# Will this change to a Trainium2 kernel pass its check?

The kernel runs 3 model parts in a row (granite350, mixerl, yuan) on the 8 cores of one Trainium2 chip. It is written with Tile and Bass and kept as a source tree under src/, which a build step joins into one file. The check builds it, runs it in the instruction-level simulator with the race detector on, and compares the outputs with a reference. The source before the change passes.

## The change

~~~diff
--- a/src/common/arena.py
+++ b/src/common/arena.py
@@ -2,7 +2,7 @@
 from src.common.isa import BANK, BF, F32, P
 CONSTS = {
     "ident": ((128,), BF), "mask": ((128,), BF), "mask_t": ((2, 128), BF), "ones": ((128,), F32), "neg": ((128,), F32),
-    "onesb": ((128,), BF), "negb": ((128,), BF), "half": ((8,), F32), "rows": ((128,), BF), "cols": ((36,), F32),
+    "onesb": ((128,), BF), "negb": ((128,), BF), "half": ((8,), F32), "rows": ((128,), BF), "cols": ((60,), F32),
 }
 GRANITE_W = {"g_wo": ((8, 128), BF), "g_wgu": ((8, 512), BF), "g_wd": ((2, 1024), BF)}
 MIXER_W = {"m_wtu": ((3, 512), BF), "m_wtd": ((4, 384), BF), "m_wup": ((8, 512), BF), "m_wdn": ((4, 1024), BF), "m_vec": ((5, 128), BF)}
@@ -17,7 +17,7 @@
     "g_nm": ((2,), BF), "g_p": ((8, 2, 128), BF), "g_rs": ((2,), F32), "g_mixn": ((128,), BF),
 }
 GRANITE_FFN = {
-    "g_xs": ((8, 128), BF), "g_mix": ((8, 128), BF), "g_mixg": ((3, 8, 128), BF), "g_x1n": ((8, 128), F32), "g_x1b": ((128,), BF),
+    "g_xs": ((8, 128), BF), "g_mix": ((8, 128), BF), "g_mixg": ((3, 8, 128), BF), "g_x1n": ((8, 128), F32), "g_x1b": ((2, 128), BF),
     "g_junk1": ((8, 128), BF), "g_x1": ((8, 65), F32), "g_x1g": ((3, 8, 65), F32), "g_hr": ((8,), F32), "g_cc": ((8,), F32),
     "g_th": ((256,), F32), "g_tmp": ((256,), F32), "g_hid": ((256,), BF), "g_hidt": ((2, 128), BF),
 }
--- a/src/common/columns.py
+++ b/src/common/columns.py
@@ -1,13 +1,15 @@
 from src.common.isa import BF
-ROWS = {"g_a": 0, "g_m": 8, "b_tu": 9, "b_td": 13, "b_up": 16, "y_g": 20}
-COUNT = 36
-def turn(k, bank, at):
+ROWS = {"g_a": 0, "g_m": 32, "b_tu": 33, "b_td": 37, "b_up": 40, "y_g": 44}
+GROUPS = [(0, 8), (32, 60)]
+COUNT = 60
+def turn(k, g, bank, at):
     nc, m = k.nc, k.t
     pe, act, dve, pool = at
-    turned = bank[:].bitcast(BF)[:, 0:COUNT]
-    nc.tensor.transpose(turned, m.rows[0:COUNT, :], m.ident[0:COUNT, 0:COUNT]).then_inc(k.pe, 1)
+    a, b = GROUPS[g]
+    turned = bank[:].bitcast(BF)[:, 0 : b - a]
+    nc.tensor.transpose(turned, m.rows[a:b, :], m.ident[a:b, a:b]).then_inc(k.pe, 1)
     nc.vector.wait_ge(k.pe, pe + 1)
-    nc.vector.tensor_copy(m.cols[:], turned).then_inc(k.dve, 1)
+    nc.vector.tensor_copy(m.cols[:, a:b], turned).then_inc(k.dve, 1)
     return pe + 1, act, dve + 1, pool
 def col(k, name, i=0):
     return k.t.cols[:, ROWS[name] + i : ROWS[name] + i + 1]
--- a/src/common/parts.py
+++ b/src/common/parts.py
@@ -1,6 +1,7 @@
 from src.common import exchange, pe as group
 from src.common.isa import P
 SLOTS, PIECES = 3, 15
+GRANITE, MIXER, YUAN = (0, 1, 2, 3, 4, 8, 9, 10), (5, 6, 7), (11, 12, 13, 14)
 def spread(k, q, at, banks, left):
     nc, s = k.nc, q % SLOTS
     pe, act, dve, pool = at
--- a/src/granite350/ffn.py
+++ b/src/granite350/ffn.py
@@ -44,7 +44,7 @@
     for half, b in enumerate(banks):
         nc.tensor.wait_ge(*left["bank", b])
         group.product(nc, k.banks[b][:], [(m.g_hidt[:, j], m.g_wd[:, j, half * 512 : half * 512 + 512]) for j in range(2)]).then_inc(k.pe, 1)
-    at = parts.spread(k, t, (pe + 2, act, dve, pool), banks, left)
+    at = parts.spread(k, parts.GRANITE[t], (pe + 2, act, dve, pool), banks, left)
     if t + SLOTS < TILES:
         nc.gpsimd.wait_ge(*left["x1 read", t])
         exchange.credit(k, k.x1_ok[s])
--- a/src/granite350/finish.py
+++ b/src/granite350/finish.py
@@ -4,13 +4,13 @@
 from src.granite350.config import RESIDUAL
 def add(k, t, at, left):
     nc, m = k.nc, k.t
-    pe, act, dve, pool = parts.collect(k, t, at, GATE[0], left)
+    pe, act, dve, pool = parts.collect(k, parts.GRANITE[t], at, GATE[0], left)
     nc.vector.wait_ge(k.pe, pe)
     nc.vector.scalar_tensor_tensor(out=m.g_y[:, t], in0=k.banks[GATE[0]][:, 0:P], scalar=RESIDUAL, in1=m.g_x1n[:, t], op0=A.mult, op1=A.add).then_inc(k.dve, 1)
     left["y0", t] = left["bank", GATE[0]] = (k.dve, dve + 1)
     nc.gpsimd.wait_ge(k.dve, dve + 1)
     to, slot, landed = (m.g_yall0, t, k.y0_in[0]) if t < 3 else (m.g_yall1, t - 3, k.y0_in[1])
     exchange.gather(k, to[:, slot], m.g_y[:, t], landed)
-    parts.release(k, t, left)
+    parts.release(k, parts.GRANITE[t], left)
     return pe, act, dve + 1, pool
 
--- a/src/granite350/output.py
+++ b/src/granite350/output.py
@@ -25,7 +25,7 @@
     nc.vector.wait_ge(k.pe, pe + 1)
     nc.vector.scalar_tensor_tensor(out=m.g_x1n[:, t], in0=b, scalar=RESIDUAL, in1=m.g_xs[:, t], op0=A.mult, op1=A.add).then_inc(k.dve, 1)
     nc.vector.wait_ge(k.dve, dve + 1)
-    nc.vector.tensor_copy(m.g_x1b[:], m.g_x1n[:, t]).then_inc(k.dve, 1)
+    nc.vector.tensor_copy(m.g_x1b[:, t % 2], m.g_x1n[:, t]).then_inc(k.dve, 1)
     nc.scalar.wait_ge(k.dve, dve + 1)
     stat = m.g_x1[:, t, 64:65]
     nc.scalar.activation(out=m.g_junk1[:, t], in_=m.g_x1n[:, t], func=F.Square, scale=2.0**-4, accum_out=stat).then_inc(k.act, 1)
@@ -38,7 +38,8 @@
     b = k.banks[GATE[1]][:].bitcast(BF)[:, 0:P]
     nc.tensor.wait_ge(*left["x1", t])
     nc.tensor.wait_ge(*left["bank", GATE[1]])
-    group.turn(nc, b, [m.g_x1b[:]], m.ident).then_inc(k.pe, 1)
+    group.turn(nc, b, [m.g_x1b[:, t % 2]], m.ident).then_inc(k.pe, 1)
+    nc.scalar.wait_ge(*left["columns"])
     nc.scalar.wait_ge(k.pe, pe + 1)
     nc.scalar.activation(out=m.g_x1[:, t, 0:64].bitcast(BF), in_=b, func=F.Copy, scale=columns.col(k, "g_m")).then_inc(k.act, 1)
     left["bank", GATE[1]] = (k.act, act + 1)
--- a/src/granite350/plan.py
+++ b/src/granite350/plan.py
@@ -7,8 +7,9 @@
     "granite350_w_gate": (None, ALL), "granite350_w_up": (None, ALL), "granite350_w_down": (ALL, None), "granite350_g_m": (ALL,),
 }
 FIRST = 0
-LOAD = {"xs": 1, "rows": 2, "wqkv": 3, "rows of others": 7, "cs": 9, "wo": 15, "wgu": 18, "wd": 22}
+LOAD = {"xs": 1, "rows": 2, "wqkv": 3, "cs": 9, "wo": 15, "wgu": 18, "wd": 22}
 X = [0, 6, 8, 16, 17, 20, 21, 23]
+ROWS_OF_OTHERS = [7, 11, 12, 13, 14]
 STATS = [(0, 3), (3, 8)]
 COUNT = 24
 def loads(k):
--- a/src/granite350/prepare.py
+++ b/src/granite350/prepare.py
@@ -2,14 +2,14 @@
 from src.common.arena import PEAKS
 from src.common.isa import A
 from src.common.stream import RING
-from src.granite350.plan import LOAD
+from src.granite350.plan import LOAD, ROWS_OF_OTHERS
 def fold(k, at, left):
     nc, m = k.nc, k.t
     nc.tensor.wait_ge(*left["ident"])
-    for n in (2, 7, 11, 12, 13, 14):
-        nc.tensor.wait_ge(k.ring[n % RING], 16 * (n // RING + 1))
-    pe, act, dve, pool = columns.turn(k, k.banks[PEAKS], at)
-    left["columns"] = left["bank", PEAKS] = (k.dve, dve)
+    n = LOAD["rows"]
+    nc.tensor.wait_ge(k.ring[n % RING], 16 * (n // RING + 1))
+    pe, act, dve, pool = columns.turn(k, 0, k.banks[PEAKS], at)
+    left["bank", PEAKS] = (k.dve, dve)
     for n in range(LOAD["wqkv"], LOAD["wqkv"] + 3):
         nc.vector.wait_ge(k.ring[n % RING], 16 * (n // RING + 1))
     nc.vector.wait_ge(k.dve, dve)
@@ -17,4 +17,12 @@
         nc.vector.tensor_scalar(out=m.g_wqkv[:, c], in0=m.g_wqkv[:, c], scalar1=columns.col(k, "g_a", c), scalar2=None, op0=A.mult).then_inc(k.dve, 1)
     left["w_qkv"] = (k.dve, dve + 8)
     return pe, act, dve + 8, pool
+def others(k, at, left):
+    nc = k.nc
+    for n in ROWS_OF_OTHERS:
+        nc.tensor.wait_ge(k.ring[n % RING], 16 * (n // RING + 1))
+    nc.tensor.wait_ge(*left["bank", PEAKS])
+    at = columns.turn(k, 1, k.banks[PEAKS], at)
+    left["columns"] = left["bank", PEAKS] = (k.dve, at[2])
+    return at
 
--- a/src/mixerl/channels.py
+++ b/src/mixerl/channels.py
@@ -2,7 +2,7 @@
 from src.common.arena import HIDDEN, MIXED_UP
 from src.common.isa import A, BF, F, P
 from src.common.stream import RING
-from src.mixerl.config import FIRST_PIECE, TILES
+from src.mixerl.config import TILES
 from src.mixerl.plan import LOAD
 def hand_out(k, at, left):
     nc, m = k.nc, k.t
@@ -54,5 +54,5 @@
                 nc.tensor.wait_ge(*left["hid", j])
             mm = nc.tensor.matmul(k.banks[b][:], lhsT=m.m_hid[:, j, i * P : i * P + P], rhs=m.m_wdn[:, j, half * 512 : half * 512 + 512], start=j == 0, stop=j == 3)
         mm.then_inc(k.pe, 1)
-    return parts.spread(k, FIRST_PIECE + i, (pe + 2, act, dve, pool), banks, left)
+    return parts.spread(k, parts.MIXER[i], (pe + 2, act, dve, pool), banks, left)
 
--- a/src/mixerl/config.py
+++ b/src/mixerl/config.py
@@ -1,4 +1,3 @@
 TOKENS, TILES = 384, 3
 EPS = 1e-6
-FIRST_PIECE = 8
 
--- a/src/mixerl/finish.py
+++ b/src/mixerl/finish.py
@@ -1,11 +1,10 @@
 from src.common import exchange, parts, pe as group
 from src.common.arena import HIDDEN, MIXED_UP
 from src.common.isa import A, BF, F, P
-from src.mixerl.config import FIRST_PIECE
 def add(k, i, at, left):
     nc, m = k.nc, k.t
     bank = MIXED_UP[i % 2]
-    pe, act, dve, pool = parts.collect(k, FIRST_PIECE + i, at, bank, left)
+    pe, act, dve, pool = parts.collect(k, parts.MIXER[i], at, bank, left)
     nc.vector.wait_ge(*left["x2 + b"])
     nc.vector.wait_ge(k.pe, pe)
     nc.vector.tensor_tensor(out=m.m_y[:, i], in0=k.banks[bank][:, 0:P], in1=m.m_x2[:, i], op=A.add).then_inc(k.dve, 1)
@@ -14,7 +13,7 @@
 def send(k, i, at, left):
     k.nc.gpsimd.wait_ge(*left["y1", i])
     exchange.gather(k, k.t.m_yall[:, i], k.t.m_y[:, i], k.y1_in)
-    parts.release(k, FIRST_PIECE + i, left)
+    parts.release(k, parts.MIXER[i], left)
     return at
 def hand_over(k, i, at, left):
     nc, m = k.nc, k.t
--- /dev/null
+++ b/src/order.py
@@ -0,0 +1,23 @@
+ORDER = [
+    ("consts",), ("turn", 0), ("prepare",), ("squares", 0), ("scales", 0), ("turn", 1), ("project", 0), ("others",), ("squares", 1), ("project", 1),
+    ("split", 0), ("peak", 0, 0), ("split", 1), ("turn", 2), ("scales", 1), ("row", 0), ("turn", 3), ("peak", 1, 0), ("project", 2), ("weights", 0),
+    ("norm", 0), ("row", 1), ("split", 2), ("project", 3), ("mix", 0), ("peak", 2, 0), ("send", 0), ("weights", 1), ("norm", 1), ("split", 3),
+    ("peak", 2, 1), ("turn", 4), ("mix", 1), ("turn", 5), ("send", 1), ("row", 2), ("resid", 0), ("project", 4), ("rturn", 0), ("peak", 3, 0),
+    ("weights", 2), ("norm", 2), ("peak", 3, 1), ("resid", 1), ("project", 5), ("row", 3), ("rturn", 1), ("mix", 2), ("split", 4), ("gate", 0),
+    ("turn", 6), ("peak", 4, 0), ("weights", 3), ("peak", 4, 1), ("norm", 3), ("hturn", 0), ("send", 2), ("split", 5), ("peak", 4, 2), ("resid", 2),
+    ("down", 0), ("peak", 4, 3), ("rturn", 2), ("mix", 3), ("row", 4), ("gate", 1), ("peak", 5, 0), ("fold", 0), ("project", 6), ("hturn", 1),
+    ("peak", 5, 1), ("weights", 4), ("split", 6), ("norm", 4), ("peak", 5, 2), ("down", 1), ("peak", 5, 3), ("mix", 4), ("turn", 7), ("row", 5),
+    ("gate", 2), ("peak", 6, 0), ("project", 7), ("fold", 1), ("send", 3), ("hturn", 2), ("peak", 6, 1), ("send", 4), ("weights", 5), ("add", 1),
+    ("peak", 6, 2), ("down", 2), ("peak", 6, 3), ("split", 7), ("row", 6), ("norm", 5), ("add", 0), ("peak", 7, 0), ("resid", 3), ("mix", 5),
+    ("peak", 7, 1), ("resid", 4), ("rturn", 3), ("peak", 7, 2), ("mstat", 0, 1), ("add", 2), ("peak", 7, 3), ("mstat", 0, 0), ("mstat", 0, 2),
+    ("send", 5), ("weights", 6), ("row", 7), ("norm", 6), ("gate", 3), ("mcenter", 0), ("mix", 6), ("mscale", 0), ("weights", 7), ("send", 6),
+    ("rturn", 4), ("hturn", 3), ("mup",), ("norm", 7), ("mix", 7), ("resid", 5), ("down", 3), ("mdn", 0), ("mdn", 1), ("mstat", 1, 0), ("mdn", 2),
+    ("send", 7), ("mstat", 1, 1), ("mstat", 1, 2), ("gate", 4), ("hturn", 4), ("mcenter", 1), ("add", 3), ("mscale", 1), ("rturn", 5), ("resid", 6),
+    ("mout",), ("resid", 7), ("down", 4), ("gate", 5), ("rturn", 6), ("hturn", 5), ("fold", 2), ("rturn", 7), ("add", 4), ("fold", 3), ("fold", 4),
+    ("mcup", 2), ("mcup", 3), ("fold", 5), ("mcup", 0), ("mcup", 1), ("mcdn", 0), ("mcdn", 1), ("gate", 6), ("mbias",), ("madd", 0), ("fold", 6),
+    ("msend", 0), ("down", 5), ("madd", 1), ("mhand", 0), ("hturn", 6), ("mcdn", 2), ("msend", 1), ("down", 6), ("mhand", 1), ("gate", 7),
+    ("hturn", 7), ("madd", 2), ("msend", 2), ("down", 7), ("add", 6), ("add", 5), ("fold", 7), ("add", 7), ("yscale", 0), ("ygate", 0, 0),
+    ("ygate", 0, 1), ("yhid", 0, 0), ("yhid", 0, 1), ("yscale", 1), ("ygate", 1, 1), ("yturn", 0), ("ygate", 1, 0), ("yhid", 1, 1), ("yhid", 1, 0),
+    ("ydn", 0, 0), ("yturn", 1), ("ydn", 0, 1), ("ydn", 1, 0), ("yadd", 0, 0), ("ydn", 1, 1), ("yadd", 0, 1), ("yadd", 1, 0), ("yadd", 1, 1),
+]
+
--- a/src/schedule.py
+++ b/src/schedule.py
@@ -1,9 +1,10 @@
-from src.common import consts, exchange, stream
+from src import order
+from src.common import consts, stream
 from src.granite350 import attend, ffn, finish as granite_finish, front, output, plan as granite_plan, prepare, scales
 from src.mixerl import channels, finish as mixer_finish, norm, plan as mixer_plan, tokens
 from src.yuan import down, fold, gate, plan as yuan_plan
 STEPS = {
-    "consts": consts.emit, "prepare": prepare.fold, "squares": scales.squares, "scales": scales.scales, "turn": front.turn, "project": front.project, "split": front.split,
+    "consts": consts.emit, "prepare": prepare.fold, "others": prepare.others, "squares": scales.squares, "scales": scales.scales, "turn": front.turn, "project": front.project, "split": front.split,
     "peak": attend.peak, "row": attend.row, "weights": attend.weights, "norm": attend.norm, "mix": attend.mix, "send": output.send_mix,
     "resid": output.residual, "rturn": output.turn, "gate": ffn.gate, "hturn": ffn.turn, "down": ffn.down, "add": granite_finish.add,
     "mstat": norm.stats, "mcenter": norm.center, "mscale": norm.scale, "mup": tokens.up, "mdn": tokens.down,
@@ -11,28 +12,6 @@
     "mhand": mixer_finish.hand_over, "msend": mixer_finish.send,
     "fold": fold.fold, "yscale": gate.scales, "ygate": gate.gate, "yhid": gate.hidden, "yturn": gate.turn, "ydn": down.down, "yadd": down.add,
 }
-def front_of(t):
-    return [("project", t), ("split", t), *[("peak", t, j) for j in range(len(attend.jobs(t)))], ("row", t), ("weights", t), ("norm", t), ("mix", t), ("send", t)]
-ORDER = [("consts",), ("squares", 0), ("turn", 0), ("prepare",), ("squares", 1), ("scales", 0), ("turn", 1), ("scales", 1)]
-for _t in range(8):
-    ORDER += [*front_of(_t), ("fold", _t)]
-    if _t < 6:
-        ORDER += [("turn", _t + 2)]
-    if _t > 1:
-        ORDER += [("resid", _t - 2), ("rturn", _t - 2)]
-    if _t > 3:
-        ORDER += [("gate", _t - 4), ("hturn", _t - 4), ("down", _t - 4)]
-    if _t > 4:
-        ORDER += [("add", _t - 5)]
-ORDER += [("mstat", 0, 0), ("mstat", 0, 1), ("mstat", 0, 2), ("mcenter", 0), ("mscale", 0), ("mup",), ("mdn", 0), ("mdn", 1), ("mdn", 2)]
-ORDER += [("mstat", 1, 0), ("mstat", 1, 1), ("mstat", 1, 2), ("mcenter", 1), ("mscale", 1), ("mout",), ("mbias",)]
-ORDER += [("resid", 6), ("rturn", 6), ("gate", 4), ("hturn", 4), ("down", 4), ("mcup", 0), ("resid", 7), ("rturn", 7), ("add", 3)]
-for _t in range(5, 8):
-    ORDER += [("gate", _t), ("hturn", _t), ("down", _t), ("mcup", _t - 4), ("add", _t - 1)]
-ORDER += [("add", 7), ("mcdn", 0), ("mcdn", 1), ("mcdn", 2)]
-ORDER += [("madd", 0), ("mhand", 0), ("madd", 1), ("mhand", 1), ("msend", 0), ("msend", 1), ("madd", 2), ("msend", 2)]
-ORDER += [("yscale", 0), ("yscale", 1), ("ygate", 0, 0), ("yhid", 0, 0), ("ygate", 0, 1), ("yhid", 0, 1), ("ygate", 1, 0), ("yhid", 1, 0), ("yturn", 0)]
-ORDER += [("ygate", 1, 1), ("yhid", 1, 1), ("ydn", 0, 0), ("ydn", 0, 1), ("yturn", 1), ("yadd", 0, 0), ("ydn", 1, 0), ("yadd", 0, 1), ("ydn", 1, 1), ("yadd", 1, 0), ("yadd", 1, 1)]
 def run(k):
     stream.issue(k, granite_plan.loads(k), granite_plan.FIRST)
     stream.issue(k, mixer_plan.loads(k), mixer_plan.FIRST)
@@ -40,7 +19,7 @@
     left["yuan loads"] = yuan_plan.loads(k)
     stream.issue(k, left["yuan loads"][0:8], yuan_plan.FIRST)
     at = (0, 0, 0, 0)
-    for what, *args in ORDER:
+    for what, *args in order.ORDER:
         at = STEPS[what](k, *args, at, left)
     return at
 
--- a/src/yuan/config.py
+++ b/src/yuan/config.py
@@ -2,5 +2,4 @@
 EPS = 1e-6
 HIDDEN = 688
 BLOCKS = [(j * 128, min(128, 688 - j * 128)) for j in range(6)]
-FIRST_PIECE = 11
 
--- a/src/yuan/down.py
+++ b/src/yuan/down.py
@@ -1,7 +1,7 @@
 from src.common import exchange, parts, pe as group
 from src.common.isa import A, P
 from src.common.stream import RING
-from src.yuan.config import BLOCKS, FIRST_PIECE
+from src.yuan.config import BLOCKS
 from src.yuan.plan import LOAD
 def down(k, i, h, at, left):
     nc, m = k.nc, k.t
@@ -14,10 +14,10 @@
         cols = slice(h * 1024 + q * 512, h * 1024 + q * 512 + 512)
         nc.tensor.wait_ge(*left["bank", b])
         group.product(nc, k.banks[b][:], [(m.y_hidt[0:n, i, j], m.y_wd[0:n, j, cols]) for j, (_, n) in enumerate(BLOCKS)]).then_inc(k.pe, 1)
-    return parts.spread(k, FIRST_PIECE + 2 * i + h, (pe + 2, act, dve, pool), banks, left)
+    return parts.spread(k, parts.YUAN[2 * i + h], (pe + 2, act, dve, pool), banks, left)
 def add(k, i, h, at, left):
     nc, m = k.nc, k.t
-    q, bank = FIRST_PIECE + 2 * i + h, 4 * i + 1 + h
+    q, bank = parts.YUAN[2 * i + h], 4 * i + 1 + h
     pe, act, dve, pool = parts.collect(k, q, at, bank, left)
     nc.vector.wait_ge(k.pe, pe)
     nc.vector.tensor_tensor(out=m.y_y[:, i, h], in0=k.banks[bank][:, 0:P], in1=m.m_y[:, i], op=A.add).then_inc(k.dve, 1)
--- a/src/yuan/gate.py
+++ b/src/yuan/gate.py
@@ -30,7 +30,8 @@
     nc, m = k.nc, k.t
     pe, act, dve, pool = at
     b = k.banks[4 * i][:].bitcast(BF)
-    nc.tensor.wait_ge(*left["y hidden", i, 1])
+    for h in range(2):
+        nc.tensor.wait_ge(*left["y hidden", i, h])
     group.turn(nc, b, [m.y_hid[:, i, a : a + n] for a, n in BLOCKS], m.ident).then_inc(k.pe, 1)
     nc.scalar.wait_ge(k.pe, pe + 1)
     nc.scalar.copy(m.y_hidt[:, i, 0:5].rearrange("p j n -> p (j n)"), b[:, 0:640]).then_inc(k.act, 1)
~~~

## Review

The diff replaces the generated order by a fixed list, renumbers parts pieces, splits the column turn into two groups and doubles g_x1b. Where are cols, rows and g_x1b placed, which tiles share their bytes, and which banks carry the names PEAKS, GATE, HIDDEN and MIXED_UP?

~~~text
$ cat -n src/common/arena.py | sed -n '1,64p'
1	from types import SimpleNamespace
2	from src.common.isa import BANK, BF, F32, P
3	CONSTS = {
4	    "ident": ((128,), BF), "mask": ((128,), BF), "mask_t": ((2, 128), BF), "ones": ((128,), F32), "neg": ((128,), F32),
5	    "onesb": ((128,), BF), "negb": ((128,), BF), "half": ((8,), F32), "rows": ((128,), BF), "cols": ((36,), F32),
6	}
7	GRANITE_W = {"g_wo": ((8, 128), BF), "g_wgu": ((8, 512), BF), "g_wd": ((2, 1024), BF)}
8	MIXER_W = {"m_wtu": ((3, 512), BF), "m_wtd": ((4, 384), BF), "m_wup": ((8, 512), BF), "m_wdn": ((4, 1024), BF), "m_vec": ((5, 128), BF)}
9	YUAN_W = {"y_w": ((8, 1376), BF), "y_wd": ((6, 2048), BF), "y_stage": ((2, 1376), BF), "y_fold": ((2, 688), F32)}
10	KEPT = {
11	    "m_bs": ((2, 3, 6), F32), "m_bg": ((2, 3, 8, 6), F32), "g_yall0": ((3, 8, 128), BF), "g_yall1": ((5, 8, 128), BF),
12	    "g_y": ((8, 128), BF), "m_y": ((3, 128), BF), "part": ((3, 1024), BF), "parts": ((3, 8, 128), BF),
13	}
14	GRANITE_FRONT = {
15	    "g_x": ((8, 1024), BF), "g_wqkv": ((8, 256), BF), "g_cs": ((8, 2, 32), BF),     "g_rstd": ((8,), F32), "g_junk": ((8, 128), BF), "g_xt": ((2, 8, 128), BF), "g_ss": ((8,), F32), "g_ssg0": ((8, 3), F32), "g_ssg1": ((8, 5), F32), "g_csr": ((2, 32), F32), "g_t1": ((3, 2, 32), F32), "g_t2": ((3, 2, 32), F32),
16	    "g_qk": ((2, 192), BF), "g_q": ((8, 2, 128), BF), "g_k": ((1024,), BF), "g_v": ((8, 66), BF), "g_nmx": ((2, 2), F32),
17	    "g_nm": ((2,), BF), "g_p": ((8, 2, 128), BF), "g_rs": ((2,), F32), "g_mixn": ((128,), BF),
18	}
19	GRANITE_FFN = {
20	    "g_xs": ((8, 128), BF), "g_mix": ((8, 128), BF), "g_mixg": ((3, 8, 128), BF), "g_x1n": ((8, 128), F32), "g_x1b": ((128,), BF),
21	    "g_junk1": ((8, 128), BF), "g_x1": ((8, 65), F32), "g_x1g": ((3, 8, 65), F32), "g_hr": ((8,), F32), "g_cc": ((8,), F32),
22	    "g_th": ((256,), F32), "g_tmp": ((256,), F32), "g_hid": ((256,), BF), "g_hidt": ((2, 128), BF),
23	}
24	MIXER = {
25	    "m_mv": ((3, 2), F32), "m_rs": ((3,), F32), "m_h": ((3, 128), F32), "m_hb": ((3, 128), BF),
26	    "m_u": ((4, 128), BF), "m_x2": ((3, 128), F32), "m_h2t": ((384,), BF), "m_h2g": ((8, 384), BF), "m_hid": ((4, 384), BF),
27	    "m_yall": ((3, 8, 128), BF), "m_junk": ((2, 128), BF), "y_t": ((130,), F32), "y_g": ((8, 130), F32),
28	}
29	YUAN = {
30	    "y_hr": ((2,), F32), "y_cc": ((2,), F32), "y_th": ((2, 688), F32), "y_tmp": ((2, 688), F32), "y_hid": ((2, 688), BF),
31	    "y_hidt": ((2, 6, 128), BF), "y_y": ((2, 2, 128), BF), "y_yall0": ((2, 8, 128), BF), "y_yall1": ((2, 8, 128), BF),
32	}
33	LAYOUT = [
34	    ("consts", CONSTS, None), ("granite_w", GRANITE_W, None), ("mixer_w", MIXER_W, None), ("yuan_w", YUAN_W, None), ("kept", KEPT, None),
35	    ("front", GRANITE_FRONT, None), ("ffn", GRANITE_FFN, None), ("mixer", MIXER, "front"), ("yuan", YUAN, "ffn"),
36	]
37	SIZE = {BF: 2, F32: 4}
38	FRONT, PEAKS, WEIGHTS, MIXED, GATE = (0, 1), 2, (3, 4), 5, (6, 7)
39	HIDDEN, MIXED_UP = (0, 1, 2, 3), (4, 5)
40	def bytes_of(shape, dtype):
41	    n = SIZE[dtype]
42	    for d in shape:
43	        n *= d
44	    return (n + 31) // 32 * 32
45	def offsets():
46	    base, end, out = {}, 0, {}
47	    for region, tensors, on in LAYOUT:
48	        at = base[region] = end if on is None else base[on]
49	        for name, (shape, dtype) in tensors.items():
50	            out[name] = at
51	            at += bytes_of(shape, dtype)
52	        end = max(end, at)
53	    return out, end
54	def slab_of(nc):
55	    return nc.sbuf_tensor("slab", [P, offsets()[1] // 4], F32)
56	def open_slab(nc):
57	    table, size = offsets()
58	    start = nc.sbuf_base - size
59	    assert start % 32 == 0
60	    return SimpleNamespace(
61	        **{name: nc.alloc_sbuf_tensor_at(name, [P, *shape], dtype, offset=start + table[name])
62	           for _, tensors, _ in LAYOUT for name, (shape, dtype) in tensors.items()})
63	def open_banks(nc):
64	    return [nc.alloc_psum_tensor(f"bank{i}", [P, BANK], F32) for i in range(8)]
~~~

Line 35 of arena.py puts mixer on front and yuan on ffn; PEAKS is bank 2, GATE banks 6 and 7, HIDDEN 0 to 3, MIXED_UP 4 and 5. Hazards: mixer tiles over live front tiles, three parts slots under new piece numbers, banks reused early, column groups read before their turn, g_x1b slots, count-based waits. How do spread, collect and release use slots and semaphores?

~~~text
$ cat -n src/common/parts.py | sed -n '1,29p'
1	from src.common import exchange, pe as group
2	from src.common.isa import P
3	SLOTS, PIECES = 3, 15
4	def spread(k, q, at, banks, left):
5	    nc, s = k.nc, q % SLOTS
6	    pe, act, dve, pool = at
7	    if q >= SLOTS:
8	        nc.vector.wait_ge(k.parts_ok[s], exchange.CREDIT * (q // SLOTS))
9	        nc.scalar.wait_ge(k.parts_ok[s], exchange.CREDIT * (q // SLOTS))
10	    nc.vector.wait_ge(k.pe, pe - 1)
11	    nc.vector.tensor_copy(k.t.part[:, s, 0:512], k.banks[banks[0]][:]).then_inc(k.dve, 1)
12	    nc.scalar.wait_ge(k.pe, pe)
13	    nc.scalar.copy(k.t.part[:, s, 512:1024], k.banks[banks[1]][:]).then_inc(k.act, 1)
14	    left["bank", banks[0]], left["bank", banks[1]] = (k.dve, dve + 1), (k.act, act + 1)
15	    nc.gpsimd.wait_ge(k.dve, dve + 1)
16	    nc.gpsimd.wait_ge(k.act, act + 1)
17	    exchange.scatter(k, k.t.parts[:, s], k.t.part[:, s], k.parts_in[s])
18	    return pe, act + 1, dve + 1, pool
19	def collect(k, q, at, bank, left):
20	    nc, s = k.nc, q % SLOTS
21	    nc.tensor.wait_ge(k.parts_in[s], exchange.PIECE * (q // SLOTS + 1))
22	    nc.tensor.wait_ge(*left["bank", bank])
23	    group.total(nc, k.banks[bank][:, 0:P], k.t.parts[:, s], k.t.ident).then_inc(k.pe, 1)
24	    left["parts read", q] = (k.pe, at[0] + 1)
25	    return at[0] + 1, at[1], at[2], at[3]
26	def release(k, q, left):
27	    if q + SLOTS < PIECES:
28	        k.nc.gpsimd.wait_ge(*left["parts read", q])
29	        exchange.credit(k, k.parts_ok[q % SLOTS])
~~~

parts.py lines 7 to 29 wait by slot q % 3 and count q // 3, with credits sent from release. The new order hands each slot its pieces in rising order, with each release listed before the next spread of that slot. What do gate, turn and down in ffn.py read, write and wait for, and do any counts assume a step order?

~~~text
$ cat -n src/granite350/ffn.py | sed -n '1,51p'
1	from src.common import exchange, parts, pe as group, rms, swiglu
2	from src.common.arena import GATE
3	from src.common.isa import BF, P
4	from src.common.stream import RING
5	from src.granite350.config import EPS, HIDDEN, SLOTS, TILES
6	from src.granite350.plan import LOAD
7	def gate(k, t, at, left):
8	    nc, m, s = k.nc, k.t, t % SLOTS
9	    pe = at[0]
10	    g, u = (k.banks[b][:, 0:HIDDEN] for b in GATE)
11	    landed = (k.x1_in[s], exchange.PIECE * (t // SLOTS + 1))
12	    half_r, scale = m.g_hr[:, t : t + 1], m.g_cc[:, t : t + 1]
13	    at = rms.gate_scales(k, at, m.g_x1g[:, s, :, 64:65].rearrange("p r o -> p (r o)"), half_r, scale, EPS, landed)
14	    x = [m.g_x1g[:, s, r, 0:64].bitcast(BF) for r in range(8)]
15	    for n in (LOAD["wgu"], LOAD["wgu"] + 1):
16	        nc.tensor.wait_ge(k.ring[n % RING], 16 * (n // RING + 1))
17	    nc.tensor.wait_ge(*landed)
18	    for b, bank, c in ((g, GATE[0], 0), (u, GATE[1], HIDDEN)):
19	        nc.tensor.wait_ge(*left["bank", bank])
20	        group.product(nc, b, [(x[r], m.g_wgu[:, r, c : c + HIDDEN]) for r in range(8)]).then_inc(k.pe, 1)
21	    at = swiglu.activate(k, (pe + 2, *at[1:]), g, u, half_r, scale, m.g_th[:], m.g_tmp[:], m.g_hid[:], (at[3] - 1, at[3], pe + 1, pe + 2))
22	    left["hidden", t] = (k.dve, at[2])
23	    left["bank", GATE[0]] = left["bank", GATE[1]] = (k.dve, at[2])
24	    left["x1 read", t] = (k.pe, pe + 2)
25	    return at
26	def turn(k, t, at, left):
27	    nc, m = k.nc, k.t
28	    pe, act, dve, pool = at
29	    b = k.banks[GATE[0]][:].bitcast(BF)[:, 0:HIDDEN]
30	    nc.tensor.wait_ge(*left["hidden", t])
31	    nc.tensor.wait_ge(*left["bank", GATE[0]])
32	    group.turn(nc, b, [m.g_hid[:, j * P : j * P + P] for j in range(2)], m.ident).then_inc(k.pe, 1)
33	    nc.scalar.wait_ge(k.pe, pe + 1)
34	    nc.scalar.copy(m.g_hidt[:].rearrange("p j n -> p (j n)"), b).then_inc(k.act, 1)
35	    left["turned", t] = left["bank", GATE[0]] = (k.act, act + 1)
36	    return pe + 1, act + 1, dve, pool
37	def down(k, t, at, left):
38	    nc, m, s = k.nc, k.t, t % SLOTS
39	    pe, act, dve, pool = at
40	    n = LOAD["wd"]
41	    nc.tensor.wait_ge(k.ring[n % RING], 16 * (n // RING + 1))
42	    nc.tensor.wait_ge(*left["turned", t])
43	    banks = GATE[1], GATE[0]
44	    for half, b in enumerate(banks):
45	        nc.tensor.wait_ge(*left["bank", b])
46	        group.product(nc, k.banks[b][:], [(m.g_hidt[:, j], m.g_wd[:, j, half * 512 : half * 512 + 512]) for j in range(2)]).then_inc(k.pe, 1)
47	    at = parts.spread(k, t, (pe + 2, act, dve, pool), banks, left)
48	    if t + SLOTS < TILES:
49	        nc.gpsimd.wait_ge(*left["x1 read", t])
50	        exchange.credit(k, k.x1_ok[s])
51	    return at
~~~

The schedule text in the diff shows steps resid, rturn and send bound to output.py. How are g_x1b, g_mixg, g_x1g and their credits ordered there?

~~~text
$ cat -n src/granite350/output.py | sed -n '1,52p'
1	from src.common import columns, exchange, pe as group
2	from src.common.arena import GATE
3	from src.common.isa import A, BF, F, P
4	from src.common.stream import RING
5	from src.granite350.config import RESIDUAL, SLOTS, TILES
6	from src.granite350.plan import LOAD
7	def send_mix(k, t, at, left):
8	    nc, m, s = k.nc, k.t, t % SLOTS
9	    nc.gpsimd.wait_ge(*left["mix", t])
10	    if t >= SLOTS:
11	        nc.gpsimd.wait_ge(k.mix_ok[s], exchange.CREDIT * (t // SLOTS))
12	    exchange.gather(k, m.g_mixg[:, s], m.g_mix[:, t], k.mix_in[s])
13	    return at
14	def residual(k, t, at, left):
15	    nc, m, s = k.nc, k.t, t % SLOTS
16	    pe, act, dve, pool = at
17	    b = k.banks[GATE[0]][:, 0:P]
18	    n = LOAD["wo"]
19	    nc.tensor.wait_ge(k.ring[n % RING], 16 * (n // RING + 1))
20	    nc.tensor.wait_ge(k.mix_in[s], exchange.PIECE * (t // SLOTS + 1))
21	    nc.tensor.wait_ge(*left["bank", GATE[0]])
22	    group.product(nc, b, [(m.g_mixg[:, s, r], m.g_wo[:, r]) for r in range(8)]).then_inc(k.pe, 1)
23	    n = LOAD["xs"]
24	    nc.vector.wait_ge(k.ring[n % RING], 16 * (n // RING + 1))
25	    nc.vector.wait_ge(k.pe, pe + 1)
26	    nc.vector.scalar_tensor_tensor(out=m.g_x1n[:, t], in0=b, scalar=RESIDUAL, in1=m.g_xs[:, t], op0=A.mult, op1=A.add).then_inc(k.dve, 1)
27	    nc.vector.wait_ge(k.dve, dve + 1)
28	    nc.vector.tensor_copy(m.g_x1b[:], m.g_x1n[:, t]).then_inc(k.dve, 1)
29	    nc.scalar.wait_ge(k.dve, dve + 1)
30	    stat = m.g_x1[:, t, 64:65]
31	    nc.scalar.activation(out=m.g_junk1[:, t], in_=m.g_x1n[:, t], func=F.Square, scale=2.0**-4, accum_out=stat).then_inc(k.act, 1)
32	    left["bank", GATE[0]] = (k.dve, dve + 1)
33	    left["x1", t], left["mix read", t] = (k.dve, dve + 2), (k.pe, pe + 1)
34	    return pe + 1, act + 1, dve + 2, pool
35	def turn(k, t, at, left):
36	    nc, m, s = k.nc, k.t, t % SLOTS
37	    pe, act, dve, pool = at
38	    b = k.banks[GATE[1]][:].bitcast(BF)[:, 0:P]
39	    nc.tensor.wait_ge(*left["x1", t])
40	    nc.tensor.wait_ge(*left["bank", GATE[1]])
41	    group.turn(nc, b, [m.g_x1b[:]], m.ident).then_inc(k.pe, 1)
42	    nc.scalar.wait_ge(k.pe, pe + 1)
43	    nc.scalar.activation(out=m.g_x1[:, t, 0:64].bitcast(BF), in_=b, func=F.Copy, scale=columns.col(k, "g_m")).then_inc(k.act, 1)
44	    left["bank", GATE[1]] = (k.act, act + 1)
45	    nc.gpsimd.wait_ge(k.act, act + 1)
46	    if t >= SLOTS:
47	        nc.gpsimd.wait_ge(k.x1_ok[s], exchange.CREDIT * (t // SLOTS))
48	    exchange.gather(k, m.g_x1g[:, s], m.g_x1[:, t], k.x1_in[s])
49	    if t + SLOTS < TILES:
50	        nc.gpsimd.wait_ge(*left["mix read", t])
51	        exchange.credit(k, k.mix_ok[s])
52	    return pe + 1, act + 1, dve, pool
~~~

The schedule text in the diff shows peak, row, weights, norm and mix bound to attend.py. Which tiles and banks do these steps share between token tiles, and which waits guard them?

~~~text
$ cat -n src/granite350/attend.py | sed -n '1,80p'
1	from src.common import pe as group
2	from src.common.arena import MIXED, PEAKS, WEIGHTS
3	from src.common.isa import A, BF, F, P, X
4	from src.granite350.config import SCALE
5	def jobs(t):
6	    n = (t + 1) * P
7	    return [(0, 2, 0, n)] if t < 2 else [(h, h + 1, a, min(a + 512, n)) for h in range(2) for a in range(0, n, 512)]
8	def peak(k, t, j, at, left):
9	    nc, m = k.nc, k.t
10	    pe, act, dve, pool = at
11	    bank = k.banks[PEAKS]
12	    h0, h1, a, b = jobs(t)[j]
13	    w = b - a
14	    nc.tensor.wait_ge(*left["qk", t])
15	    nc.tensor.wait_ge(*left["bank", PEAKS])
16	    for h in range(h0, h1):
17	        s = bank[:, (h - h0) * w : (h - h0) * w + w]
18	        mm = nc.tensor.matmul(s, lhsT=m.g_q[0:64, t, h], rhs=m.g_k[0:64, a:b], start=True, stop=b <= t * P)
19	        if b > t * P:
20	            mm = nc.tensor.matmul(s[:, w - P : w], lhsT=m.ident[:], rhs=m.mask[:], start=False, stop=True)
21	    mm.then_inc(k.pe, 1)
22	    to = m.g_nm[:, h0:h1] if t < 4 else m.g_nmx[:, h0, a // 512 : a // 512 + 1]
23	    nc.vector.wait_ge(k.pe, pe + 1)
24	    nc.vector.tensor_reduce(out=to, in_=bank[:, 0 : (h1 - h0) * w].rearrange("p (h n) -> p h n", n=w), axis=X, op=A.max, negate=True).then_inc(k.dve, 1)
25	    dve += 1
26	    if t >= 4 and j == 3:
27	        nc.vector.wait_ge(k.dve, dve)
28	        nc.vector.tensor_tensor(out=m.g_nm[:], in0=m.g_nmx[:, :, 0], in1=m.g_nmx[:, :, 1], op=A.min).then_inc(k.dve, 1)
29	        dve += 1
30	    left["bank", PEAKS] = (k.dve, dve)
31	    return pe + 1, act, dve, pool
32	def row(k, t, at, left):
33	    nc, m = k.nc, k.t
34	    pe, act, dve, pool = at
35	    bank = k.banks[PEAKS]
36	    nc.tensor.wait_ge(*left["bank", PEAKS])
37	    for h in range(2):
38	        mm = nc.tensor.matmul(bank[64:65, h * P : h * P + P], lhsT=m.g_nm[:, h : h + 1], rhs=m.ident[:], start=True, stop=True)
39	    mm.then_inc(k.pe, 1)
40	    nc.scalar.wait_ge(k.pe, pe + 1)
41	    nc.scalar.copy(m.g_q[64:65, t].rearrange("p h n -> p (h n)"), bank[64:65, 0:256]).then_inc(k.act, 1)
42	    left["row", t] = left["bank", PEAKS] = (k.act, act + 1)
43	    return pe + 1, act + 1, dve, pool
44	def weights(k, t, at, left):
45	    nc, m = k.nc, k.t
46	    pe, act, dve, pool = at
47	    pv = k.banks[MIXED]
48	    pairs = (t + 2) // 2
49	    nc.tensor.wait_ge(*left["row", t])
50	    for p in range(pairs + 1):
51	        if p < pairs:
52	            keys = range(2 * p, min(2 * p + 2, t + 1))
53	            s = k.banks[WEIGHTS[p % 2]]
54	            nc.tensor.wait_ge(*left["bank", WEIGHTS[p % 2]])
55	            for j in keys:
56	                c = (j % 2) * 256
57	                mm = nc.tensor.matmul(s[:, c : c + 256], lhsT=m.g_k[0:65, j * P : j * P + P], rhs=m.g_q[0:65, t].rearrange("p h n -> p (h n)"), start=True, stop=j < t)
58	                if j == t:
59	                    mm = nc.tensor.matmul(s[:, c : c + 256], lhsT=m.ident[:], rhs=m.mask_t[:].rearrange("p h n -> p (h n)"), start=False, stop=True)
60	            mm.then_inc(k.pe, 1)
61	            nc.scalar.wait_ge(k.pe, pe + 1 + p)
62	            nc.scalar.activation(out=m.g_p[:, keys[0] : keys[-1] + 1].rearrange("p j h n -> p (j h n)"), in_=s[:, 0 : len(keys) * 256], func=F.Exp, scale=SCALE).then_inc(k.act, 1)
63	            left["bank", WEIGHTS[p % 2]] = (k.act, act + 1 + p)
64	        if p > 0:
65	            if p == 1:
66	                nc.tensor.wait_ge(*left["v", t])
67	                nc.tensor.wait_ge(*left["bank", MIXED])
68	            nc.tensor.wait_ge(k.act, act + p)
69	            for j in range(2 * p - 2, min(2 * p, t + 1)):
70	                for h in range(2):
71	                    mm = nc.tensor.matmul(pv[:, h * 128 : h * 128 + 65], lhsT=m.g_p[:, j, h], rhs=m.g_v[:, j, 0:65], start=j + h == 0, stop=(j, h) == (t, 1))
72	    mm.then_inc(k.pe, 1)
73	    left["mixed", t] = (k.pe, pe + pairs + 1)
74	    return pe + pairs + 1, act + pairs, dve, pool
75	def norm(k, t, at, left):
76	    nc, m = k.nc, k.t
77	    pe, act, dve, pool = at
78	    both = k.banks[MIXED][:, 0:256].rearrange("p (h n) -> p h n", h=2)
79	    nc.vector.wait_ge(*left["mixed", t])
80	    nc.vector.reciprocal(m.g_rs[:], both[:, :, 64:65].rearrange("p h o -> p (h o)")).then_inc(k.dve, 1)
~~~

The schedule text in the diff shows turn, project and split bound to front.py. Which banks and slots do these steps use, and which waits guard them?

~~~text
$ cat -n src/granite350/front.py | sed -n '1,64p'
1	from src.common import pe as group
2	from src.common.arena import FRONT
3	from src.common.isa import A, BF, P
4	from src.common.stream import RING
5	from src.granite350.plan import LOAD, X as LOADS_X
6	def turn(k, t, at, left):
7	    nc, m = k.nc, k.t
8	    pe, act, dve, pool = at
9	    bank, n = FRONT[t % 2], LOADS_X[t]
10	    b, to = k.banks[bank][:].bitcast(BF), m.g_xt[:, t % 2].rearrange("p c n -> p (c n)")
11	    nc.tensor.wait_ge(*left["ident"])
12	    nc.tensor.wait_ge(k.ring[n % RING], 16 * (n // RING + 1))
13	    nc.tensor.wait_ge(*left["bank", bank])
14	    group.turn(nc, b, [m.g_x[:, t, c * P : c * P + P] for c in range(8)], m.ident).then_inc(k.pe, 1)
15	    if t % 2 == 0:
16	        nc.vector.wait_ge(k.pe, pe + 1)
17	        nc.vector.tensor_copy(to, b).then_inc(k.dve, 1)
18	        left["x turned", t] = left["bank", bank] = (k.dve, dve + 1)
19	        return pe + 1, act, dve + 1, pool
20	    nc.scalar.wait_ge(k.pe, pe + 1)
21	    nc.scalar.copy(to, b).then_inc(k.act, 1)
22	    left["x turned", t] = left["bank", bank] = (k.act, act + 1)
23	    return pe + 1, act + 1, dve, pool
24	def project(k, t, at, left):
25	    nc, m = k.nc, k.t
26	    pe, act, dve, pool = at
27	    bank = FRONT[t % 2]
28	    qkv = k.banks[bank][:, 0:256]
29	    rstd = m.g_rstd[:, t : t + 1]
30	    nc.tensor.wait_ge(*left["x turned", t])
31	    nc.tensor.wait_ge(*left["w_qkv"])
32	    group.product(nc, qkv, [(m.g_xt[:, t % 2, c], m.g_wqkv[:, c]) for c in range(8)]).then_inc(k.pe, 1)
33	    nc.vector.wait_ge(*left["rstd", t])
34	    if t == 0:
35	        for n in (LOAD["cs"], LOAD["cs"] + 1):
36	            nc.vector.wait_ge(k.ring[n % RING], 16 * (n // RING + 1))
37	    nc.vector.tensor_scalar(out=m.g_csr[:], in0=m.g_cs[:, t], scalar1=rstd, scalar2=None, op0=A.mult).then_inc(k.dve, 1)
38	    nc.vector.wait_ge(k.pe, pe + 1)
39	    nc.vector.tensor_scalar(out=m.g_v[:, t, 0:64], in0=qkv[:, 192:256], scalar1=rstd, scalar2=None, op0=A.mult).then_inc(k.dve, 1)
40	    z = qkv[:, 0:192].rearrange("p (h s n) -> p h s n", h=3, s=2)
41	    cos = m.g_csr[:, 0:1].unsqueeze(1).broadcast_to([P, 3, 2, 32])
42	    sin = m.g_csr[:, 1:2].broadcast_to([P, 3, 32])
43	    nc.vector.wait_ge(k.dve, dve + 1)
44	    nc.vector.tensor_tensor(out=m.g_t1[:], in0=z, in1=cos, op=A.mult).then_inc(k.dve, 1)
45	    nc.vector.tensor_tensor(out=m.g_t2[:, :, 0], in0=z[:, :, 1], in1=sin, op=A.mult).then_inc(k.dve, 1)
46	    nc.vector.tensor_tensor(out=m.g_t2[:, :, 1], in0=z[:, :, 0], in1=sin, op=A.mult).then_inc(k.dve, 1)
47	    qk = m.g_qk[:, t % 2].rearrange("p (h s n) -> p h s n", h=3, s=2)
48	    nc.vector.wait_ge(k.dve, dve + 4)
49	    nc.vector.tensor_tensor(out=qk[:, :, 0], in0=m.g_t1[:, :, 0], in1=m.g_t2[:, :, 0], op=A.subtract).then_inc(k.dve, 1)
50	    nc.vector.wait_ge(k.dve, dve + 5)
51	    nc.vector.tensor_tensor(out=qk[:, :, 1], in0=m.g_t1[:, :, 1], in1=m.g_t2[:, :, 1], op=A.add).then_inc(k.dve, 1)
52	    left["v", t], left["rotated", t] = (k.dve, dve + 2), (k.dve, dve + 7)
53	    return pe + 1, act, dve + 7, pool
54	def split(k, t, at, left):
55	    nc, m = k.nc, k.t
56	    pe, act, dve, pool = at
57	    bank = k.banks[FRONT[t % 2]][:].bitcast(BF)
58	    nc.tensor.wait_ge(*left["rotated", t])
59	    group.turn(nc, bank, [m.g_qk[:, t % 2, h * 64 : h * 64 + 64] for h in range(3)], m.ident).then_inc(k.pe, 1)
60	    nc.scalar.wait_ge(k.pe, pe + 1)
61	    nc.scalar.copy(m.g_q[0:64, t].rearrange("p h n -> p (h n)"), bank[0:64, 0:256]).then_inc(k.act, 1)
62	    nc.scalar.copy(m.g_k[0:64, t * P : t * P + P], bank[0:64, 256:384]).then_inc(k.act, 1)
63	    left["qk", t] = left["bank", FRONT[t % 2]] = (k.act, act + 2)
64	    return pe + 1, act + 2, dve, pool
~~~

The printed lines of front.py, output.py, attend.py and ffn.py show each step that writes banks waiting on left["bank", b] for them, except project and split, which keep FRONT from turn. In the new order mstat 0 1 stands before add 2. What does norm.stats wait for, and on which engine?

~~~text
$ cat -n src/mixerl/norm.py | sed -n '1,42p'
1	from src.common import exchange, rms
2	from src.common.isa import A, P
3	from src.common.stream import RING
4	from src.mixerl.config import EPS, TILES
5	from src.mixerl.plan import LOAD
6	def block(k, n):
7	    return k.t.g_y if n == 0 else k.t.m_x2
8	def stats(k, n, i, at, left):
9	    nc, m = k.nc, k.t
10	    pe, act, dve, pool = at
11	    nc.vector.wait_ge(*left["y0" if n == 0 else "x2", i])
12	    nc.vector.bn_stats(out=m.m_bs[:, n, i], in_=block(k, n)[:, i]).then_inc(k.dve, 1)
13	    if i == TILES - 1:
14	        nc.gpsimd.wait_ge(k.dve, dve + 1)
15	        exchange.gather(k, m.m_bg[:, n], m.m_bs[:, n], k.stat_in[n], "R p i s -> S p i R s")
16	    return pe, act, dve + 1, pool
17	def center(k, n, at, left):
18	    nc, m = k.nc, k.t
19	    pe, act, dve, pool = at
20	    nc.vector.wait_ge(k.stat_in[n], exchange.PIECE)
21	    for i in range(TILES):
22	        nc.vector.bn_aggr(out=m.m_mv[:, i], in_=m.m_bg[:, n, i].rearrange("p r s -> p (r s)")).then_inc(k.dve, 1)
23	    nc.vector.wait_ge(k.dve, dve + 3)
24	    rms.inverse_root(k, (pe, act, dve + 3, pool), m.m_mv[:, :, 1], m.m_rs[:], EPS)
25	    j = LOAD["vec"] + 2 * n
26	    nc.vector.wait_ge(k.ring[j % RING], 16 * (j // RING + 1))
27	    for i in range(TILES):
28	        nc.vector.scalar_tensor_tensor(out=m.m_h[:, i], in0=block(k, n)[:, i], scalar=m.m_mv[:, i, 0:1], in1=m.m_vec[:, 2 * n], op0=A.subtract, op1=A.mult).then_inc(k.dve, 1)
29	        left["centered", n, i] = (k.dve, dve + 5 + i)
30	    left["deviation", n] = (k.pool, pool + 1)
31	    return pe, act, dve + 7, pool + 1
32	def scale(k, n, at, left):
33	    nc, m = k.nc, k.t
34	    pe, act, dve, pool = at
35	    j = LOAD["vec"] + 2 * n + 1
36	    nc.vector.wait_ge(k.ring[j % RING], 16 * (j // RING + 1))
37	    nc.vector.wait_ge(*left["deviation", n])
38	    for i in range(TILES):
39	        nc.vector.wait_ge(*left["centered", n, i])
40	        nc.vector.scalar_tensor_tensor(out=m.m_hb[:, i], in0=m.m_h[:, i], scalar=m.m_rs[:, i : i + 1], in1=m.m_vec[:, 2 * n + 1], op0=A.mult, op1=A.add).then_inc(k.dve, 1)
41	        left["h", n, i] = (k.dve, dve + 1 + i)
42	    return pe, act, dve + 3, pool
~~~

The preceding reads leave bank 5 open: weights 7, then mup, then norm 7 in the new order. Which banks do tokens.up and tokens.down take, and on what waits?

~~~text
$ cat -n src/mixerl/tokens.py | sed -n '1,39p'
1	from src.common import columns, pe as group
2	from src.common.arena import HIDDEN, MIXED_UP
3	from src.common.isa import A, F, P
4	from src.common.stream import RING
5	from src.mixerl.config import TILES
6	from src.mixerl.plan import LOAD
7	def up(k, at, left):
8	    nc, m = k.nc, k.t
9	    pe, act, dve, pool = at
10	    n = LOAD["wtu"]
11	    nc.tensor.wait_ge(k.ring[n % RING], 16 * (n // RING + 1))
12	    for i in range(TILES):
13	        nc.tensor.wait_ge(*left["h", 0, i])
14	        for j, b in enumerate(HIDDEN):
15	            if i == 0:
16	                nc.tensor.wait_ge(*left["bank", b])
17	            mm = nc.tensor.matmul(k.banks[b][:, 0:P], lhsT=m.m_wtu[:, i, j * P : j * P + P], rhs=m.m_hb[:, i], start=i == 0, stop=i == TILES - 1)
18	            if i == TILES - 1:
19	                mm.then_inc(k.pe, 1)
20	    for j, b in enumerate(HIDDEN):
21	        nc.scalar.wait_ge(k.pe, pe + j + 1)
22	        nc.scalar.activation(out=m.m_u[:, j], in_=k.banks[b][:, 0:P], func=F.Gelu_apprx_tanh, bias=columns.col(k, "b_tu", j)).then_inc(k.act, 1)
23	        left["bank", b] = (k.act, act + j + 1)
24	    left["u"] = (k.act, act + 4)
25	    return pe + 4, act + 4, dve, pool
26	def down(k, i, at, left):
27	    nc, m = k.nc, k.t
28	    pe, act, dve, pool = at
29	    n = LOAD["wtd"]
30	    bank = MIXED_UP[i % 2]
31	    nc.tensor.wait_ge(k.ring[n % RING], 16 * (n // RING + 1))
32	    nc.tensor.wait_ge(*left["u"])
33	    nc.tensor.wait_ge(*left["bank", bank])
34	    b = k.banks[bank][:, 0:P]
35	    group.product(nc, b, [(m.m_wtd[:, j, i * P : i * P + P], m.m_u[:, j]) for j in range(4)]).then_inc(k.pe, 1)
36	    nc.vector.wait_ge(k.pe, pe + 1)
37	    nc.vector.scalar_tensor_tensor(out=m.m_x2[:, i], in0=b, scalar=columns.col(k, "b_td", i), in1=m.g_y[:, i], op0=A.add, op1=A.add).then_inc(k.dve, 1)
38	    left["x2", i] = left["bank", bank] = (k.dve, dve + 1)
39	    return pe + 1, act, dve + 1, pool
~~~

The first lines of attend.py ended inside norm. Which waits guard g_rs and g_mixn, and which step frees bank MIXED?

~~~text
$ cat -n src/granite350/attend.py | sed -n '75,95p'
75	def norm(k, t, at, left):
76	    nc, m = k.nc, k.t
77	    pe, act, dve, pool = at
78	    both = k.banks[MIXED][:, 0:256].rearrange("p (h n) -> p h n", h=2)
79	    nc.vector.wait_ge(*left["mixed", t])
80	    nc.vector.reciprocal(m.g_rs[:], both[:, :, 64:65].rearrange("p h o -> p (h o)")).then_inc(k.dve, 1)
81	    nc.vector.wait_ge(k.dve, dve + 1)
82	    for h in range(2):
83	        nc.vector.tensor_scalar(out=m.g_mixn[:, h * 64 : h * 64 + 64], in0=both[:, h, 0:64], scalar1=m.g_rs[:, h : h + 1], scalar2=None, op0=A.mult).then_inc(k.dve, 1)
84	    left["normed", t] = (k.dve, dve + 3)
85	    return pe, act, dve + 3, pool
86	def mix(k, t, at, left):
87	    nc, m = k.nc, k.t
88	    pe, act, dve, pool = at
89	    b = k.banks[MIXED][:].bitcast(BF)[:, 0:P]
90	    nc.tensor.wait_ge(*left["normed", t])
91	    group.turn(nc, b, [m.g_mixn[:]], m.ident).then_inc(k.pe, 1)
92	    nc.scalar.wait_ge(k.pe, pe + 1)
93	    nc.scalar.copy(m.g_mix[:, t], b).then_inc(k.act, 1)
94	    left["mix", t] = left["bank", MIXED] = (k.act, act + 1)
95	    return pe + 1, act + 1, dve, pool
~~~

Bank 5 stays clear: up takes 0 to 3, and mdn 1 follows mix 7. norm.py waits for left["y0", i] alone, so mstat 0 1 before add 2 blocks nothing. The column turn is split in two groups over m.rows and m.cols. Which granite loads fill which rows of m.rows, and in which ring position?

~~~text
$ cat -n src/granite350/plan.py | sed -n '1,30p'
1	import concourse.bass as bass
2	from src.common.columns import ROWS
3	from src.common.isa import P
4	ALL, QUADS = ("core_a", "core_b", "hbm"), ("core_a", "core_b")
5	SPEC = {
6	    "granite350_w_q": (None, ALL), "granite350_w_k": (None, QUADS), "granite350_w_v": (None, QUADS), "granite350_w_o": (None, ALL),
7	    "granite350_w_gate": (None, ALL), "granite350_w_up": (None, ALL), "granite350_w_down": (ALL, None), "granite350_g_m": (ALL,),
8	}
9	FIRST = 0
10	LOAD = {"xs": 1, "rows": 2, "wqkv": 3, "rows of others": 7, "cs": 9, "wo": 15, "wgu": 18, "wd": 22}
11	X = [0, 6, 8, 16, 17, 20, 21, 23]
12	STATS = [(0, 3), (3, 8)]
13	COUNT = 24
14	def loads(k):
15	    m = k.t
16	    g = {n[len("granite350_") :]: v for n, v in k.ins.items() if n.startswith("granite350_")}
17	    rows = lambda name: g[name].rearrange("(c p) n -> p c n", p=P)
18	    core = k.nc.sync.partition_id()
19	    x = [(m.g_x[:, t], g["x"][t * P : t * P + P]) for t in range(8)]
20	    def row(to, name):
21	        src = k.ins[name].rearrange("(c p) -> c p", p=P)
22	        return m.rows[ROWS[to] : ROWS[to] + src.shape[0], :], src
23	    cs = [(m.g_cs[:, :, i], rows(n)) for i, n in enumerate(("cos", "sin"))]
24	    out = [x[0], (m.g_xs[:], rows("x")[:, :, bass.ds(core * P, P)]), row("g_a", "granite350_g_a")]
25	    out += [(m.g_wqkv[:, :, 0:128], rows("w_q")), (m.g_wqkv[:, :, 128:192], rows("w_k")), (m.g_wqkv[:, :, 192:256], rows("w_v"))]
26	    out += [x[1], row("g_m", "granite350_g_m"), x[2], *cs, row("b_tu", "mixerl_b_tu0"), row("b_td", "mixerl_b_td0"), row("b_up", "mixerl_b_c0up"), row("y_g", "yuan_g_m")]
27	    out += [(m.g_wo[:], rows("w_o")), x[3], x[4], (m.g_wgu[:, :, 0:256], rows("w_gate")), (m.g_wgu[:, :, 256:512], rows("w_up"))]
28	    out += [x[5], x[6], (m.g_wd[:], rows("w_down")), x[7]]
29	    assert len(out) == COUNT
30	    return out
~~~

The new waits on rows loads 2, 7 and 11 to 14 cover groups 0:8 and 32:60, as plan.py lists them. By arena.py the tile cols grows from 160 to 256 bytes and g_x1b from 256 to 512 bytes. What SBUF byte limit per partition and what allowed start partition for PE operands, such as rows 32 to 60, do the docs give?

~~~text
$ grep -rnE '[Kk]i?B.{0,20}(per|/) ?partition|bytes per partition|usable|start partition|partition.{0,30}(0, ?32|0/32)|(0, ?32|0/32).{0,30}partition' docs
(library or docs, not printed)
~~~

memories/01-sbuf.md line 288 gives about 207.87 KiB usable, above the roughly 202 KB that arena.py sums to, so size is closed. The grep pointed to 01-tensor-engine.md lines 431 to 456 for operand starts. May a 28-row transpose start at partition 32 with 128 output partitions?

~~~text
$ cat -n docs/trainium-docs/engines/01-tensor-engine.md | sed -n '405,460p'
(library or docs, not printed)
~~~

For matmuls, the tensor-engine page derives the row tile from where the operands start, 32 included (line 431), and slices small-K operands in groups of 32 partitions (line 455); 28 rows from partition 32 stay inside one such group. Does the changed kernel pass the check?

## Verdict

1. The change reorders steps, renumbers pieces, splits the column turn and doubles g_x1b. Waits travel in left and at, so a step must follow its producers.
2. Parts slots (heaviest risk): parts.py 7-29 counts q // 3 per slot. Slot 0 takes 0,3,6,9,12, slot 1 takes 1,4,7,10,13, slot 2 takes 2,5,8,11,14, each rising. Every spread follows the release it needs: msend 0 before down 5, msend 1 before down 6, msend 2 before down 7.
3. Banks: project and split take no bank wait, but turn 6 and turn 7 follow split 4 and split 5. mup takes banks 0-3 (tokens.py 14-16), so it may stand before norm 7; mdn 1 takes bank 5 after mix 7.
4. Mixer over front: the mixer tiles, y_t and y_g included, end at byte 26272 of the region, below g_q, g_k, g_v and g_p; mcenter follows project 7.
5. Credits: send t follows rturn t-3; rturn t follows down t-3. g_x1b: resid t follows rturn t-2, and its DVE waits on a later PE count.
6. mstat 0 i waits on its own add, mstat 1 i on its own mdn (norm.py 11); the gather is at i == 2, listed last.
7. Columns: loads 2, then 7 and 11-14, are awaited; rturn waits on left["columns"].
8. yturn waits for both halves. SBUF needs about 202 KB of 207.87 KiB.
9. Open: the build step joining src/order.py, and the partition-32 transpose, supported by docs alone; both likely hold.

Forecast: passes.

## The check

~~~text
tile_stack_granite350_mixerl_yuan.py: 34 modules, 998 lines
Relative error of output 0 in the simulator: 1.575e-03
Relative error of output 1 in the simulator: 3.305e-03
Relative error of output 2 in the simulator: 4.399e-03
1 passed
~~~

## What the pass rests on

The check passed, with relative errors 1.575e-03, 3.305e-03 and 4.399e-03, so both open points came out well. The safety rests most on each release standing before the next spread of its slot. If msend 1 moves behind down 6, does the spread of piece 9 still get the credit of piece 6?

In src/order.py, msend 1 stands before down 6. It releases piece 6, which sends the third credit for parts_ok[0]. down 6 spreads piece 9 in slot 0 and waits on vector and scalar for 16 * (9 // 3) = 48, while releases 0 and 3 give 32. With the two steps swapped, gpsimd reaches that release after it waits for the copies of piece 9, and those copies wait for the release. Each of the 8 cores runs the same order, so the run should deadlock on parts_ok[0].

~~~diff
--- a/src/order.py
+++ b/src/order.py
@@ -15,7 +15,7 @@
     ("send", 7), ("mstat", 1, 1), ("mstat", 1, 2), ("gate", 4), ("hturn", 4), ("mcenter", 1), ("add", 3), ("mscale", 1), ("rturn", 5), ("resid", 6),
     ("mout",), ("resid", 7), ("down", 4), ("gate", 5), ("rturn", 6), ("hturn", 5), ("fold", 2), ("rturn", 7), ("add", 4), ("fold", 3), ("fold", 4),
     ("mcup", 2), ("mcup", 3), ("fold", 5), ("mcup", 0), ("mcup", 1), ("mcdn", 0), ("mcdn", 1), ("gate", 6), ("mbias",), ("madd", 0), ("fold", 6),
-    ("msend", 0), ("down", 5), ("madd", 1), ("mhand", 0), ("hturn", 6), ("mcdn", 2), ("msend", 1), ("down", 6), ("mhand", 1), ("gate", 7),
+    ("msend", 0), ("down", 5), ("madd", 1), ("mhand", 0), ("hturn", 6), ("mcdn", 2), ("down", 6), ("msend", 1), ("mhand", 1), ("gate", 7),
     ("hturn", 7), ("madd", 2), ("msend", 2), ("down", 7), ("add", 6), ("add", 5), ("fold", 7), ("add", 7), ("yscale", 0), ("ygate", 0, 0),
     ("ygate", 0, 1), ("yhid", 0, 0), ("yhid", 0, 1), ("yscale", 1), ("ygate", 1, 1), ("yturn", 0), ("ygate", 1, 0), ("yhid", 1, 1), ("yhid", 1, 0),
     ("ydn", 0, 0), ("yturn", 1), ("ydn", 0, 1), ("ydn", 1, 0), ("yadd", 0, 0), ("ydn", 1, 1), ("yadd", 0, 1), ("yadd", 1, 0), ("yadd", 1, 1),
~~~

Likely a deadlock of the run on all 8 cores: vector and scalar should wait in down 6 for parts_ok[0] to reach 48 while it stays at 32, and gpsimd should wait for the piece 9 copies ahead of msend 1.

~~~text
tile_stack_granite350_mixerl_yuan.py: 34 modules, 998 lines
E   concourse.bass_interp.DeadlockException: Deadlock detected!
Core 7 deadlocked waiting for Sem154 (Activation_sequencer_88), sem=0 is_ge 1 in I-2923
Core 7 deadlocked waiting for Sem130 (parts_ok0), sem=32 is_ge 48 in I-2320
Core 7 deadlocked waiting for Sem130 (parts_ok0), sem=32 is_ge 48 in I-2322
Core 7 deadlocked waiting for Sem103 (dve), sem=223 is_ge 224 in I-2325
Core 7 deadlocked waiting for Sem102 (act), sem=126 is_ge 127 in I-2353
(cores stuck: [0, 1, 2, 3, 4, 5, 6, 7]; every core's waits and its program are in check.log)
1 failed
~~~

## Why

In the changed kernel, src/order.py lists msend 1 before down 6. Through release in src/common/parts.py, msend 1 sends the credit for piece 6, the third on parts_ok[0]. down 6 spreads piece 9 in the same slot, where vector and scalar wait for 48. With the two steps swapped, gpsimd waits for the copies of piece 9 ahead of that release, and those copies wait for the credit. That run deadlocked: Core 7 showed parts_ok0 at 32 against 48, and all eight cores were stuck. The passing run does not separate the other reorderings, the split column turn or the second g_x1b slot. In the source before the change and in the version that passed, msend 1 stood before the next spread of its slot; in the version that deadlocked it stood after.

Read before the verdict: src/common/arena.py:1-64, src/common/parts.py:1-29, src/granite350/ffn.py:1-51, src/granite350/output.py:1-52, src/granite350/attend.py:1-80, src/granite350/front.py:1-64, src/mixerl/norm.py:1-42, src/mixerl/tokens.py:1-39, src/granite350/attend.py:75-95, src/granite350/plan.py:1-30, docs/trainium-docs/engines/01-tensor-engine.md:405-460.
